# Will this change to a Trainium2 kernel pass its check?

The kernel runs 3 model parts in a row (gemma, jetmoe, whisper) on the 8 cores of one Trainium2 chip. It is written with Tile and Bass and kept as a source tree under src/, which a build step joins into one file. The check builds it, runs it in the instruction-level simulator with the race detector on, and compares the outputs with a reference. The source before the change passes.

## The change

~~~diff
--- a/src/common/plan.py
+++ b/src/common/plan.py
@@ -51,7 +51,7 @@
 DOWN_BANKS = ((0, 3), (3, 3), (6, 3), (9, 3), (12, 2), (14, 2))
 CUT_BANKS = ({"vector": 0, "scalar": 1}, {"vector": 2, "scalar": 3}, {"vector": 4}, {"scalar": 5})
 TURN_BANKS = ((6, 7), (6, 7), (0, 1), (4, 5))
-SUM_BANKS = ({"vector": 2, "scalar": 3}, {"vector": 6, "scalar": 7}, {"vector": 6}, {"scalar": 7})
+SUM_BANKS = ({"vector": 2, "scalar": 3}, {"vector": 6, "scalar": 7}, {"vector": 0}, {"scalar": 1})
 WHISPER_BANKS = {
     "b_qkv": 2, "columns": 5,
     "x_own": 3, "hT": (7, 5), "qk": 6, "v": 7, "qk_turned": 5, "qkc_turned": 7,
--- a/src/jetmoe/order.py
+++ b/src/jetmoe/order.py
@@ -7,7 +7,7 @@
 from src.common.plan import JETMOE
 from src.common.program import Layer
 from src.jetmoe.combine import collect, copy_sums, finish_sums, hand_on, send_rows, start_sums, store
-from src.jetmoe.config import BATCHES, BLOCKS_BEFORE, D, E, ND, OWN, TB
+from src.jetmoe.config import BATCHES, BLOCKS_BEFORE, D, E, N_GROUPS, ND, OWN, TB
 from src.jetmoe.dispatch import (
     evacuate_gathered, gather_tile, norm_scales, slot_scales, slot_scales_prepare, sum_squares, transpose_half,
 )
@@ -108,14 +108,16 @@
     k.rows_sent = k.ex.last_send
     yield
     k.ex.announce(shared)
+    for g in range(N_GROUPS):
+        start_sums(k, g)
     for i, groups in enumerate(BATCHES):
-        for g in groups:
-            start_sums(k, g)
         k.ex.announce(rows[i])
         for g in groups:
             finish_sums(k, g)
             copy_sums(k, g)
         hand_on(k, i)
+    k.handed_on = k.ex.last_send
+    yield
     k.ex.settle()
 def fallback(k):
     flag = k.nc.values_load(k.flag[:], min_val=0, max_val=N_CORES * E + E)
--- a/src/schedule.py
+++ b/src/schedule.py
@@ -48,6 +48,8 @@
     run(head, 1)
     run(tail, 1)
     head.send(j.rows_sent)
+    run(tail, 1)
+    head.send(j.handed_on)
     run(tail)
     run(head)
     jetmoe.fallback(j)
--- a/src/whisper/cross_kv.py
+++ b/src/whisper/cross_kv.py
@@ -4,7 +4,7 @@
 from src.common.plan import KV_BANKS
 from src.whisper.config import HF, NF, NK
 from src.whisper.vectors import vector_units
-ON_ACT = (1, 2)
+ON_ACT = (0,)
 def conflicts(pending, name):
     return pending[0] == "T" and name[0] != "T" and pending[1] == name[1]
 def kv_units(k):
--- a/src/whisper/loads.py
+++ b/src/whisper/loads.py
@@ -1,21 +1,21 @@
 from src.common.base import P
 from src.common.stream import in_steps, row, runs, tiles_of, whole
 from src.whisper.config import CW, D, IN_FLIGHT, LAST, LATE_IN_FLIGHT, NC, NF, NK, NM, UP
-def vectors(k):
-    k.space.lay(k, "first", rowsA=[2, D], b_qkv=[1, 3, CW], b_ck=[1, 320])
+def vectors(k, own):
+    k.space.lay(k, "first", rowsA=[2, D], b_qkv=[1, 3, CW], w_qkv=(3, own), b_ck=[1, 320])
     k.space.lay(k, "first", rowsB=[4, D], rowsO=[3, CW], b_cv=[1, 320], b_cq=[1, CW], b_up=[1, UP])
     def rows(tile, names):
         return [tile], [(tile[n : n + 1], row(k.ins[s][:])) for n, s in enumerate(names.split())]
     qkv = [k.b_qkv], [(k.b_qkv[:, n], row(k.ins["b_" + s][:])) for n, s in enumerate("qkv")]
-    first = [rows(k.rowsA, "g_a b_a"), qkv, rows(k.b_ck, "b_ck")]
     rest = [rows(k.rowsB, "g_c b_c g_m b_m"), rows(k.rowsO, "b_o b_co b_down")]
-    return first, [*rest, rows(k.b_cv, "b_cv"), rows(k.b_cq, "b_cq"), rows(k.b_up, "b_up")]
+    rest += [rows(k.b_cv, "b_cv"), rows(k.b_cq, "b_cq"), rows(k.b_up, "b_up")]
+    return [rows(k.rowsA, "g_a b_a"), qkv], rows(k.b_ck, "b_ck"), rest
 def load_early(k):
     ins = k.ins
     heads, own = (2, [P, 5, 320]), [P, NK, CW]
-    first, rest = vectors(k)
+    first, bias_k, rest = vectors(k, own)
     k.mem = [k.tile("first", "mem0", [P, D])]
-    k.space.lay(k, "first", w_ck=heads, w_qkv=(3, own))
+    k.space.lay(k, "first", w_ck=heads)
     k.mem += [k.tile("first", f"mem{f}", [P, D]) for f in range(1, NF)]
     k.space.lay(k, "first", w_cv=heads, w_cq=own)
     k.space.lay(k, "first", w_oO=[P, NC, CW], w_oC=[P, 2, CW])
@@ -26,14 +26,17 @@
         return k.mem[f], memr[:, f]
     def halves(tiles, src):
         return [(t, src[:, 5 * n : 5 * n + 5]) for n, t in enumerate(tiles)]
-    w_q, w_k, w_v = [(w, runs(ins["w_" + s], NK)) for w, s in zip(k.w_qkv, "qkv")]
+    w_qkv = [(w, runs(ins["w_" + s], NK)) for w, s in zip(k.w_qkv, "qkv")]
     mid = ins["w_o"][:, :].rearrange("(i r) c -> i r c", r=320)[:, 128:192].rearrange("i (s q) c -> i s (q c)", q=2)
     w_o = [([k.w_oO], [(k.w_oO[:, 0::2], wo[0:128]), (k.w_oO[:, 1::2], wo[192:320])])]
     w_o += [([k.w_oC], [(k.w_oC[:].rearrange("p q c -> p (q c)"), mid)])]
     w_cq = (k.w_cq, runs(ins["w_cq"], NK))
-    k.stream.load("whisper_k", [*first, *(whole(*load) for load in (mem(0), *halves(k.w_ck, wck)))])
-    k.frame_loads = [*(whole(*load) for load in (mem(1), mem(2), w_q, w_k, w_v)), *w_o, *rest]
+    k.stream.load("whisper_qkv", [*first, *(whole(*load) for load in w_qkv)])
+    k.k_loads = [bias_k, *(whole(*load) for load in (mem(0), *halves(k.w_ck, wck)))]
+    k.frame_loads = [*(whole(*load) for load in (mem(1), mem(2))), *w_o, *rest]
     k.next_loads = [whole(*load) for load in (mem(3), mem(4), mem(5), w_cq, *halves(k.w_cv, wcv))]
+def load_k(k, after):
+    k.stream.load("whisper_k", k.k_loads, after=after)
 def load_frames(k, after):
     k.stream.load("whisper_frames", k.frame_loads, after=after)
 def load_next(k):
--- a/src/whisper/order.py
+++ b/src/whisper/order.py
@@ -14,7 +14,7 @@
 from src.whisper.cross_query import (
     cross_q, cross_q_products, cross_q_tiles, cross_qc_tile, fold_cq, spread_cq, swap_cq,
 )
-from src.whisper.loads import load_early, load_frames, load_last, load_late, load_next
+from src.whisper.loads import load_early, load_frames, load_k, load_last, load_late, load_next
 from src.whisper.mlp import exchange_partials, final_residual, fold_up, gather_output, mlp, reduce_columns
 from src.whisper.plan import core_registers, remote_tiles
 from src.whisper.project import co_projection, o_projection, residual, residual_columns
@@ -36,24 +36,24 @@
     k.remote = remote_tiles(k)
     load_early(k)
     rows_sent = yield
-    load_frames(k, rows_sent)
+    load_k(k, rows_sent)
     k.nc.scalar.preload_act_table_set("natural_log_exp_and_others")
     make_zeros(k, "first")
-    keep_warm(k, 9, 7)
     core_registers(k)
     constants(k)
     k.background = Background(k, kv_units(k), conflicts)
     k.lnA, out = feature_columns(k, k.rowsA, "early", "lnA", "columns", F32)
     out()
     qkv_bias(k)
+    keep_warm(k, 5, 7)
     k.ex = Exchange(k.net, [tile[:] for tile in k.remote], sends=20, lanes=1, tally=True)
+    handed_on = yield
+    load_frames(k, handed_on)
     k.ex.everyone(k.hello[:], k.second[:], repeat="R p q -> S (R p) q")
-    k.background.run("T00 T01 k_bias K00a K01a K00b K01b")
+    k.background.run("T00 T01 k_bias")
     k.background.settle()
     yield
     k.ex.settle()
-    k.background.run("T10 T11 T20 K10 K11")
-    k.background.settle()
 def connect(k, handed):
     (x,) = handed.columns(D)
     k.x = x[0:T, :]
@@ -64,7 +64,7 @@
     ln1_normalize(k)
     load_late(k, after=k.mark["x"])
     ln1_transpose(k)
-    warm(4, 4)
+    run("K00 K01")
     out = residual_columns(k)
     project_qkv(k, 0)
     project_qkv(k, 1)
@@ -75,11 +75,11 @@
     drip(k)
     project_qkv(k, 2)
     self_transposes(k)
-    run("M0 T21")
+    run("T10 T11 T20")
     self_scores(k, 0)
     self_scores(k, 1)
     evacuate_v(k)
-    run("T30 K20 K21 T31")
+    run("K10 K11 M0 T21")
     warm(1, 0)
     self_softmax(k, 0)
     self_softmax(k, 1)
@@ -88,14 +88,14 @@
     self_mix(k, (0, 1))
     gather_mixO(k)
     drip(k)
-    run("T40")
+    run("T30 K20 K21")
     self_transposes_c(k)
-    run("K30")
+    run("T31 T40")
     self_scores(k, 2)
     self_softmax(k, 2)
-    run("K31")
+    run("K30")
     self_mix_transpose(k, (2,))
-    warm(1, 4)
+    warm(1, 0)
     self_mix(k, (2,))
     gather_mixC(k)
     drip(k, 2)
@@ -103,7 +103,7 @@
     run = k.background.run
     row_tables(k)
     late_constants(k)
-    run("own")
+    run("own K31")
     k.background.settle()
     k.res1 = residual(k, k.xb, 4, 0, "res1")
     o_projection(k, lambda: run("T41 M2"), lambda: run("norms"))
--- a/src/whisper/vectors.py
+++ b/src/whisper/vectors.py
@@ -63,7 +63,7 @@
             nc.tensor.matmul(ps[:, n : n + 1], lhsT=k.b_ck[:, 192 * n : 192 * n + 128], rhs=one, start=True, stop=True)
         for lo in (0, 64):
             nc.tensor.matmul(ps[lo : lo + 64, 2:3], lhsT=k.b_ck[:, 128:192], rhs=one, start=True, stop=True)
-        return lambda: copy(nc, "vector", k.b_ckf[:], ps[:])
+        return lambda: copy(nc, "scalar", k.b_ckf[:], ps[:])
     def norms():
         k.lnB, out = feature_columns(k, k.rowsB, "work", "lnB", bank())
         return out
~~~

## Review

The change moves the order of the JetMoE tail and the Whisper head in src/schedule.py, so this read asks how the generators head and tail are stepped and what each send hands over.

~~~text
$ cat -n src/schedule.py | sed -n '1,80p'
1	from src.common.steps import run
2	from src.gemma import order as gemma
3	from src.jetmoe import order as jetmoe
4	from src.whisper import order as whisper
5	def run_layers(program):
6	    with program.tc.manual_schedule():
7	        g, j, w = gemma.Gemma(program), jetmoe.Jetmoe(program), whisper.Whisper(program)
8	        gemma.attention(g)
9	        gemma.first_group(g)
10	        gemma_to_jetmoe(g, j)
11	        jetmoe.before_routed(j)
12	        jetmoe.routed(j)
13	        jetmoe_to_whisper(j, w)
14	        whisper.self_attention(w)
15	        whisper.self_output(w)
16	        whisper.cross_attention(w)
17	        whisper.cross_mixing(w)
18	        whisper.cross_output(w, stores=lambda: jetmoe.collected(j))
19	def gemma_to_jetmoe(g, j):
20	    mlp, tail = gemma.other_groups(g), gemma.output(g, first=jetmoe.D)
21	    run(mlp, 1)
22	    jetmoe.begin(j)
23	    run(mlp)
24	    jetmoe.route(j, 0)
25	    run(tail, 1)
26	    jetmoe.prefetch(j, after=g.hidden_sent)
27	    jetmoe.receive(j, gemma.handed(g))
28	    for t in range(3):
29	        run(tail, 1)
30	        if t == 0:
31	            jetmoe.load_routed(j, 1)
32	        else:
33	            jetmoe.route(j, t)
34	    run(tail, 1)
35	    jetmoe.tile_ahead(j, 0, between=lambda: run(tail, 1))
36	    jetmoe.tile_ahead(j, 1)
37	    run(tail, 1)
38	    jetmoe.load_routed(j, 2, after=g.last_sum)
39	    jetmoe.last_tiles(j)
40	    run(tail)
41	    jetmoe.connect(j)
42	    for t in range(4):
43	        gemma.store(g, t)
44	    jetmoe.load_shared_down(j)
45	    jetmoe.load_routed(j, 3)
46	def jetmoe_to_whisper(j, w):
47	    head, tail = whisper.prepare(w), jetmoe.combine(j)
48	    run(head, 1)
49	    run(tail, 1)
50	    head.send(j.rows_sent)
51	    run(tail)
52	    run(head)
53	    jetmoe.fallback(j)
54	    whisper.connect(w, jetmoe.handed(j))
55	    jetmoe.open_root(j)
56	    w.drips += jetmoe.collections(j)
~~~

The read showed head stepped once, tail once, head.send, then tail and head run out, with jetmoe.fallback after both at line 53. This read asks what src/jetmoe/order.py does around combine and fallback, before the change.

~~~text
$ cat -n src/jetmoe/order.py | sed -n '60,139p'
60	    transpose_half(k, b, 1, "scalar")
61	    gather_tile(k, b)
62	def last_tiles(k):
63	    sum_squares(k, 0)
64	    gather_tile(k, 2)
65	    transpose_half(k, 2, 0, "vector")
66	    transpose_half(k, 2, 1, "scalar")
67	    sum_squares(k, 1)
68	    norm_scales(k, 0)
69	    gather_tile(k, 3)
70	    for b in (2, 3):
71	        sum_squares(k, b)
72	    for h in range(2):
73	        transpose_half(k, 3, h, "vector")
74	    norm_scales(k, 1)
75	def connect(k):
76	    remote = [k.hs_all[:], k.sx[0:OWN, :], k.x_next[:], *(tile[:] for tile in k.y_recv)]
77	    k.ex = Exchange(k.net, remote, sends=3 + len(BATCHES) + 2, lanes=len(BATCHES) + 1)
78	def before_routed(k):
79	    shared_products(k, 0)
80	    hs = [shared_activate(k, 0)]
81	    shared_products(k, 1)
82	    slot_scales_prepare(k)
83	    slot_scales(k)
84	    hs.append(shared_activate(k, 1))
85	    evacuate_gathered(k, (ND - 1,))
86	    shared_products(k, 2)
87	    shared_turn(k, 0, hs[0])
88	    evacuate_gathered(k, range(0, 4))
89	    shared_turn(k, 1, hs[1])
90	    hs.append(shared_activate(k, 2))
91	    evacuate_gathered(k, range(4, BLOCKS_BEFORE))
92	    shared_products(k, 3)
93	    shared_turn(k, 2, hs[2])
94	def routed(k):
95	    p = k.pipe
96	    keep_own_rows(k)
97	    gate_section(k, p)
98	    sent = shared_gather_send(k)
99	    load_window_starts(k)
100	    up_start_section(k, p)
101	    for arrival in sent:
102	        k.ex.announce(arrival)
103	    up_section(k, p)
104	    down_section(k, p)
105	def combine(k):
106	    shared = shared_rows_exchange(k)
107	    rows = [send_rows(k, i) for i in range(len(BATCHES))]
108	    k.rows_sent = k.ex.last_send
109	    yield
110	    k.ex.announce(shared)
111	    for i, groups in enumerate(BATCHES):
112	        for g in groups:
113	            start_sums(k, g)
114	        k.ex.announce(rows[i])
115	        for g in groups:
116	            finish_sums(k, g)
117	            copy_sums(k, g)
118	        hand_on(k, i)
119	    k.ex.settle()
120	def fallback(k):
121	    flag = k.nc.values_load(k.flag[:], min_val=0, max_val=N_CORES * E + E)
122	    with k.tc.If(flag > 0):
123	        recompute_dense(k)
124	def open_root(k):
125	    k.ex_root = Exchange(k.net, [k.y[:]], sends=len(BATCHES) * TB, lanes=len(BATCHES), stream="root")
126	def collections(k):
127	    return [lambda i=i, b=b: collect(k, i, b) for b in range(TB) for i in range(len(BATCHES))]
128	def collected(k):
129	    k.ex_root.root_arrived([k.y[:]])
130	    look_back(k.nc, [k.y])
131	    return [lambda _, b=b: store(k, b) for b in range(TB)]
132	def handed(k):
133	    return Handed([k.x_next[:]])
~~~

combine yields once at line 109, then starts, finishes and hands on per batch in lines 111 to 118. This read asks how the sums are started, finished and copied in src/jetmoe/combine.py and which banks they take.

~~~text
$ cat -n src/jetmoe/combine.py | sed -n '1,80p'
1	from src.common.base import P, SP, ts
2	from src.common.evacuate import copy
3	from src.common.handover import spread_rows
4	from src.common.matmul import accumulate
5	from src.common.plan import SUM_BANKS
6	from src.jetmoe.config import batch_columns, BATCHES, GROUPS, in_batch, OWN, TB
7	def send_rows(k, i):
8	    pattern = "R (S r) u f -> S (R r) u f"
9	    return k.ex.scatter(k.y_recv[i][:], k.y_send[i][:], pattern, announce=False, lane=i > 0)
10	def sum_places(g):
11	    width, (_, at) = GROUPS[g][1] * P // len(SUM_BANKS[g]), in_batch(g)
12	    for n, (name, b) in enumerate(SUM_BANKS[g].items()):
13	        yield slice(at + n * width, at + (n + 1) * width), b, name
14	def start_sums(k, g):
15	    at = batch_columns(in_batch(g)[0]).start
16	    for cols, b, _ in sum_places(g):
17	        k.sums[b] = k.bank(b, [OWN, cols.stop - cols.start])
18	        sx = k.sx[:, at + cols.start : at + cols.stop]
19	        accumulate(k.nc, k.sums[b][:], [(k.pair[:], sx)], stop=False, skip_group_check=True)
20	def finish_sums(k, g):
21	    rows = k.y_recv[in_batch(g)[0]]
22	    for cols, b, _ in sum_places(g):
23	        pairs = [(k.weigh[:, u, :], rows[:, u, cols]) for u in range(2)]
24	        accumulate(k.nc, k.sums[b][:], pairs, start=False, skip_group_check=True)
25	def copy_sums(k, g):
26	    for cols, b, name in sum_places(g):
27	        copy(k.nc, name, k.mine[in_batch(g)[0]][:, cols], k.sums[b][:])
28	def hand_on(k, i):
29	    spread_rows(k.ex, k.x_next, k.mine[i][0 : OWN // TB, :], batch_columns(i))
30	def collect(k, i, b):
31	    cols, own = batch_columns(i), OWN // TB
32	    k.ex_root.root(
33	        lambda rank: [(k.y[ts(rank, own), b, cols], k.mine[i][ts(b, own), :])], [k.y[:]], own=True, wait=False
34	    )
35	def store(k, b):
36	    for _, rank in k.net.peers.arms([SP]):
37	        if not rank:
38	            k.stream.store([(k.out[ts(b, P), :], k.y[:, b, :])])
~~~

The sums take the banks of SUM_BANKS through k.bank. This read asks what src/common/plan.py gives for the banks and memory that the change touches.

~~~text
$ cat -n src/common/plan.py | sed -n '1,80p'
1	from src.common.arena import check_apart
2	CONST = (210688, 2304)
3	GEMMA = {
4	    "h2": (0, 18432),
5	    "hid0": (18432, 18432),
6	    "hid1": (36864, 18432),
7	    "hid2": (55296, 18432),
8	    "hid3": (73728, 18432),
9	    "wo": (92160, 9216),
10	    "wr": (101376, 9216),
11	    "w0": (110592, 24576),
12	    "w1": (135168, 24576),
13	    "w2": (159744, 24576),
14	    "keep": (184320, 26368),
15	}
16	GEMMA_Y = (162176, 18432)
17	JETMOE = {
18	    "ring": (0, 90112),
19	    "hs_all": (90112, 11264),
20	    "mine2": (105472, 1024),
21	    "mine0": (159744, 1536),
22	    "xT": (110592, 16384),
23	    "recv": (126976, 8192),
24	    "rows": (135168, 8064),
25	    "ws": (143232, 11264),
26	    "early": (154496, 5248),
27	    "x": (162176, 18432),
28	    "late": (180608, 3712),
29	    "keep": (184320, 23808),
30	    "next": (208128, 2560),
31	}
32	DENSE = {"w": (110592, 24576), "hid": (143232, 11264), "x": (188416, 19712)}
33	WHISPER = {
34	    "remote": (0, 32768),
35	    "first": (32768, 57344),
36	    "memT": (90112, 15360),
37	    "late": (106496, 28672),
38	    "early": (135168, 8064),
39	    "wide": (143232, 15744),
40	    "work": (180608, 27520),
41	    "x": (208128, 2560),
42	}
43	GEMMA_BANKS = {
44	    "xT": (0, 1, 6), "rot": 7, "k": 2, "v": 3, "q": (4, 5),
45	    "scores": 6, "turned": 1, "mix": 7,
46	    "gain": (2, 3), "y": (2, 3), "row_y": 1, "row_x": 1, "sum_y": 0, "sum_x": 6, "x1T": 0, "r2": 6,
47	    "w_gate": (4, 2), "w_up": (5, 3),
48	    "w_gate_piped": (0, 2, 4), "w_up_piped": (1, 3, 5),
49	    "y2": (6, 5), "row_z": (0, 0, 0, 1), "sum_z": (7, 2, 7, 0),
50	}
51	DOWN_BANKS = ((0, 3), (3, 3), (6, 3), (9, 3), (12, 2), (14, 2))
52	CUT_BANKS = ({"vector": 0, "scalar": 1}, {"vector": 2, "scalar": 3}, {"vector": 4}, {"scalar": 5})
53	TURN_BANKS = ((6, 7), (6, 7), (0, 1), (4, 5))
54	SUM_BANKS = ({"vector": 2, "scalar": 3}, {"vector": 6, "scalar": 7}, {"vector": 6}, {"scalar": 7})
55	WHISPER_BANKS = {
56	    "b_qkv": 2, "columns": 5,
57	    "x_own": 3, "hT": (7, 5), "qk": 6, "v": 7, "qk_turned": 5, "qkc_turned": 7,
58	    "self_scores": (6, 5, 7), "self_P": 6, "self_mix": 5,
59	    "project": (5, 6), "gram": 7,
60	    "memT": (0, 1),
61	    "cq_rows": 0, "cq_gb": 5, "cq": 7, "cq_turned": 7, "cqc": 5,
62	    "scores": (0, 3), "P": (0, 1, 3, 4), "norm": 0, "mix": 2, "mix_c": 5,
63	    "up_gb": 4, "x2_turned": 7, "up": (0, 1, 2, 3, 4), "ln3": 6, "down": (7, 5, 0), "reduce": 4,
64	}
65	KV_BANKS = [2, 3, 4]
66	KV_BANKS_BESIDE_SCORES = [6, 7]
67	check_apart([JETMOE[r] for r in ("ws", "early", "late")], [GEMMA[r] for r in ("hid0", "h2", "wo")])
68	check_apart([WHISPER[r] for r in ("first", "memT", "early")], [JETMOE[r] for r in ("recv", "ws", "keep")])
69	check_apart([JETMOE[r] for r in ("mine0", "mine2")], [*DENSE.values(), *(WHISPER[r] for r in WHISPER)])
70	check_apart([WHISPER[r] for r in ("remote", "first", "memT", "early")], DENSE.values())
71	check_apart([JETMOE["x"], JETMOE["next"]], [*DENSE.values(), *(WHISPER[r] for r in WHISPER if r != "x")])
72	assert GEMMA_Y == JETMOE["x"] and JETMOE["next"] == WHISPER["x"]
~~~

src/common/plan.py line 65 gives KV_BANKS 2, 3, 4 and line 56 gives b_qkv bank 2. This read asks how prepare, connect and self_attention stand in src/whisper/order.py before the change.

~~~text
$ cat -n src/whisper/order.py | sed -n '24,103p'
24	)
25	from src.whisper.vectors import constants, feature_columns, late_constants, more_constants, qkv_bias, row_tables
26	class Whisper(Layer):
27	    def __init__(self, program):
28	        super().__init__(program, "whisper", Space(program.arena, "whisper", WHISPER, WHISPER_BANKS))
29	        self.mark = {}
30	        self.oT = None
31	        self.drips = []
32	def drip(k, n=1):
33	    for _ in range(min(n, len(k.drips))):
34	        k.drips.pop(0)()
35	def prepare(k):
36	    k.remote = remote_tiles(k)
37	    load_early(k)
38	    rows_sent = yield
39	    load_frames(k, rows_sent)
40	    k.nc.scalar.preload_act_table_set("natural_log_exp_and_others")
41	    make_zeros(k, "first")
42	    keep_warm(k, 9, 7)
43	    core_registers(k)
44	    constants(k)
45	    k.background = Background(k, kv_units(k), conflicts)
46	    k.lnA, out = feature_columns(k, k.rowsA, "early", "lnA", "columns", F32)
47	    out()
48	    qkv_bias(k)
49	    k.ex = Exchange(k.net, [tile[:] for tile in k.remote], sends=20, lanes=1, tally=True)
50	    k.ex.everyone(k.hello[:], k.second[:], repeat="R p q -> S (R p) q")
51	    k.background.run("T00 T01 k_bias K00a K01a K00b K01b")
52	    k.background.settle()
53	    yield
54	    k.ex.settle()
55	    k.background.run("T10 T11 T20 K10 K11")
56	    k.background.settle()
57	def connect(k, handed):
58	    (x,) = handed.columns(D)
59	    k.x = x[0:T, :]
60	    k.nc.scalar.preload_act_table_set("natural_log_exp_and_others")
61	    load_next(k)
62	def self_attention(k):
63	    run, warm = k.background.run, partial(keep_warm, k)
64	    ln1_normalize(k)
65	    load_late(k, after=k.mark["x"])
66	    ln1_transpose(k)
67	    warm(4, 4)
68	    out = residual_columns(k)
69	    project_qkv(k, 0)
70	    project_qkv(k, 1)
71	    out()
72	    more_constants(k)
73	    evacuate_qk(k)
74	    swap_c(k)
75	    drip(k)
76	    project_qkv(k, 2)
77	    self_transposes(k)
78	    run("M0 T21")
79	    self_scores(k, 0)
80	    self_scores(k, 1)
81	    evacuate_v(k)
82	    run("T30 K20 K21 T31")
83	    warm(1, 0)
84	    self_softmax(k, 0)
85	    self_softmax(k, 1)
86	    self_mix_transpose(k, (0, 1))
87	    warm(1, 0)
88	    self_mix(k, (0, 1))
89	    gather_mixO(k)
90	    drip(k)
91	    run("T40")
92	    self_transposes_c(k)
93	    run("K30")
94	    self_scores(k, 2)
95	    self_softmax(k, 2)
96	    run("K31")
97	    self_mix_transpose(k, (2,))
98	    warm(1, 4)
99	    self_mix(k, (2,))
100	    gather_mixC(k)
101	    drip(k, 2)
102	def self_output(k):
103	    run = k.background.run
~~~

This read asks in which order the units T, K, M and V of src/whisper/cross_kv.py must run, and what ON_ACT selects.

~~~text
$ cat -n src/whisper/cross_kv.py | sed -n '1,80p'
1	from src.common.base import ALU, BF16, F32, P, ts
2	from src.common.evacuate import copy, shifted
3	from src.common.matmul import accumulate, turn
4	from src.common.plan import KV_BANKS
5	from src.whisper.config import HF, NF, NK
6	from src.whisper.vectors import vector_units
7	ON_ACT = (1, 2)
8	def conflicts(pending, name):
9	    return pending[0] == "T" and name[0] != "T" and pending[1] == name[1]
10	def kv_units(k):
11	    nc = k.nc
12	    k.space.lay(k, "memT", memT=[P, NK, HF])
13	    k.space.lay(k, "remote", kn=[P, 2 * HF], kco=[P, HF], vn=[P, NF, 320])
14	    k.space.lay(k, "remote", F32, b_ckf=[P, 3])
15	    k.kv_banks = list(KV_BANKS)
16	    def bank():
17	        k.kv_banks.append(k.kv_banks.pop(0))
18	        return k.kv_banks[-1]
19	    def frames(f):
20	        return slice(128 * f, 128 * f + 128)
21	    def transpose(f, half):
22	        def unit():
23	            pt = k.bank("memT", [P, 5, 128], BF16, turn=half)
24	            blocks = [k.mem[f][:, 5 * half + a :: NK] for a in range(5)]
25	            k.last = turn(nc, [pt[:, a, :] for a in range(5)], blocks, k.const.ident)
26	            dst = k.memT[:, 5 * half : 5 * half + 5, frames(f)]
27	            return lambda: copy(nc, "scalar" if half or f in ON_ACT else "vector", dst, pt[:])
28	        return unit
29	    def k_heads(f, n):
30	        cell = {}
31	        dst, bias = k.kn[:, HF * n + 128 * f : HF * n + 128 * f + 128], k.b_ckf[:, n : n + 1]
32	        cols = slice(192 * n, 192 * n + 128)
33	        def multiply(half):
34	            pairs = [(k.w_ck[half][:, a, cols], k.memT[:, 5 * half + a, frames(f)]) for a in range(5)]
35	            k.last = accumulate(nc, cell["ps"][:], pairs, start=half == 0, stop=half == 1)
36	        def first():
37	            cell["ps"] = k.bank(bank(), [P, 128])
38	            multiply(0)
39	        def second():
40	            multiply(1)
41	            return lambda: shifted(nc, "scalar" if n or f in ON_ACT else "vector", dst, cell["ps"][:], bias)
42	        def whole():
43	            first()
44	            return second()
45	        return first, second, whole
46	    def k_middle(f):
47	        def unit():
48	            ps = k.bank(bank(), [P, 128])
49	            for a in range(NK):
50	                for b in range(2):
51	                    nc.tensor.matmul(
52	                        ps[ts(b, 64), :], lhsT=k.w_ck[a // 5][:, a % 5, 128:192], rhs=k.memT[:, a, frames(f + b)],
53	                        start=a == 0, stop=a == NK - 1,
54	                    )
55	            def out():
56	                for b in range(2):
57	                    shifted(nc, "scalar", k.kco[0:64, frames(f + b)], ps[ts(b, 64), :], k.b_ckf[ts(b, 64), 2:3])
58	            return out
59	        return unit
60	    def v_frames(f):
61	        cell = {}
62	        def multiply(half):
63	            pairs = [(k.memT[:, 5 * half + a, frames(f)], k.w_cv[half][:, a, :]) for a in range(5)]
64	            k.last = accumulate(nc, cell["ps"][:], pairs, start=half == 0, stop=half == 1)
65	        def first():
66	            cell["ps"] = k.bank(bank(), [P, 320])
67	            multiply(0)
68	        def second():
69	            ps = cell["ps"]
70	            multiply(1)
71	            return lambda: nc.vector.tensor_tensor(out=k.vn[:, f, :], in0=ps[:], in1=k.b_cvb[:], op=ALU.add)
72	        return [first, second]
73	    k_bias, norms, own, v_bias = vector_units(k, bank)
74	    units = dict(k_bias=k_bias, norms=norms, own=own, v_bias=v_bias)
75	    for f in range(NF):
76	        v = v_frames(f)
77	        for n in range(2):
78	            units[f"T{f}{n}"] = transpose(f, n)
79	            for part, unit in zip(("a", "b", ""), k_heads(f, n)):
80	                units[f"K{f}{n}{part}"] = unit
~~~

Possible hazards are bank 0 and 1 sharing with memT, b_ckf still unwritten, Exchange counts and queue order. This read asks what qkv_bias, feature_columns, constants and the k_bias unit of src/whisper/vectors.py allocate, read and write, and on which engines.

~~~text
$ cat -n src/whisper/vectors.py | sed -n '1,80p'
1	import concourse.bass as bass
2	from src.common.base import ALU, AX, BF16, F32, P
3	from src.common.constants import diagonal, select, up_to_diagonal
4	from src.common.evacuate import copy
5	from src.common.matmul import spread_row
6	from src.whisper.config import CW, EPS, NA, NB, NK, T, TC
7	def constants(k):
8	    nc = k.nc
9	    k.mask = k.tile("first", "mask", [T, T])
10	    up_to_diagonal(nc.gpsimd, k.mask[:])
11	    k.second = k.tile("first", "second", [1, 2])
12	    nc.vector.memset(k.second[:, 0:1], 0.0)
13	    nc.vector.memset(k.second[:, 1:2], 1.0)
14	    k.eps = k.tile("first", "eps", [P, 1], F32)
15	    nc.vector.memset(k.eps[:], EPS)
16	    k.space.lay(k, "first", QA=[P, 120], QB=[P, 120], QC=[P, 120])
17	    for t in (k.QA, k.QB, k.QC):
18	        nc.vector.memset(t[:], 0.0)
19	def more_constants(k):
20	    nc = k.nc
21	    k.every16 = k.tile("first", "every16", [P, 16])
22	    with nc.allow_low_precision("sums of one 1 and zeros"):
23	        nc.vector.tensor_reduce(
24	            out=k.every16[:], in_=k.const.ident[:].rearrange("p (r s) -> p s r", s=16), axis=AX.X, op=ALU.add
25	        )
26	def late_constants(k):
27	    for t in (k.kco, k.kcr):
28	        k.nc.gpsimd.memset(t[64:128, :], 0.0)
29	    k.mark["cleared"] = k.nc.gpsimd.memset(k.OUT[:], 0.0)
30	def row_tables(k):
31	    pool = k.nc.gpsimd
32	    k.space.lay(k, "first", sel=[120, 2, 128], tok=[120, 2, T], tokC=[120, TC])
33	    pool.memset(k.sel[:], 1.0)
34	    pool.memset(k.tok[:], 0.0)
35	    pool.memset(k.tokC[:], 0.0)
36	    for j, n in enumerate((NA, NB)):
37	        select(pool, k.sel[:, j, 0:64], ALU.is_ge, 0.0, n - 1, -1, 0)
38	        select(pool, k.sel[:, j, 64:128], ALU.is_ge, 0.0, -n, 1, 0)
39	        cols = k.tok[:, j, 0:NA] if j == 0 else k.tok[:, j, NA:T]
40	        diagonal(pool, cols)
41	        diagonal(pool, cols, n)
42	    diagonal(pool, k.tokC[:], 2 * NB)
43	def qkv_bias(k):
44	    ps = k.bank("b_qkv", [T, 3, CW])
45	    spread_row(k.nc, ps[:], k.b_qkv[:], k.const)
46	    k.b_qkvb = k.tile("early", "b_qkv_bc", [T, 3, CW])
47	    copy(k.nc, "scalar", k.b_qkvb[:], ps[:])
48	def feature_columns(k, rows, region, name, bank, dtype=BF16):
49	    nc, n = k.nc, rows.shape[0]
50	    ps = k.bank(bank, [P, NK, n])
51	    for a in range(NK):
52	        nc.tensor.matmul(ps[:, a, :], lhsT=rows[:, a::NK], rhs=k.const.ident[:n, :n], start=True, stop=True)
53	    cols = k.tile(region, name, [P, NK, n], dtype)
54	    return cols, lambda: copy(nc, "vector", cols[:], ps[:])
55	def own_columns(k, m):
56	    return bass.ds(k.col0 + m, CW // 2, 2)
57	def vector_units(k, bank):
58	    nc = k.nc
59	    def k_bias():
60	        ps = k.bank(bank(), [P, 3])
61	        one = k.const.ones[0:1, 0:1]
62	        for n in range(2):
63	            nc.tensor.matmul(ps[:, n : n + 1], lhsT=k.b_ck[:, 192 * n : 192 * n + 128], rhs=one, start=True, stop=True)
64	        for lo in (0, 64):
65	            nc.tensor.matmul(ps[lo : lo + 64, 2:3], lhsT=k.b_ck[:, 128:192], rhs=one, start=True, stop=True)
66	        return lambda: copy(nc, "vector", k.b_ckf[:], ps[:])
67	    def norms():
68	        k.lnB, out = feature_columns(k, k.rowsB, "work", "lnB", bank())
69	        return out
70	    def own():
71	        ps = k.bank(bank(), [80, 2, 7])
72	        for m in range(2):
73	            nc.tensor.matmul(
74	                ps[:, m, 0:4], lhsT=k.rowsB[:, own_columns(k, m)], rhs=k.const.ident[:4, :4], start=True, stop=True
75	            )
76	            nc.tensor.matmul(ps[:, m, 4:7], lhsT=k.rowsO[:, m::2], rhs=k.const.ident[:3, :3], start=True, stop=True)
77	        k.own = k.tile("work", "own", [80, 2, 7], F32)
78	        return lambda: copy(nc, "vector", k.own[:], ps[:])
79	    def v_bias():
80	        ps = k.bank(bank(), [P, 320])
~~~

k_bias writes b_ckf on vector at line 66 of vectors.py. This grep asks in which files Background, Exchange, Stream and keep_warm are defined, and where last_send and rows_sent are used.

~~~text
$ grep -rnE 'class (Background|Exchange|Stream|Layer|Net|Network)|def (keep_warm|run|turn|accumulate|look_back|spread_row|make_zeros|load|everyone|announce|settle|scatter|core_registers|remote_tiles)\b|last_send|rows_sent|import Exchange|import Background|_sent\b' src
src/jetmoe/order.py:3:from src.common.exchange import Exchange
src/jetmoe/order.py:108:    k.rows_sent = k.ex.last_send
src/jetmoe/routed.py:12:    def run(self, order, before=()):
src/whisper/order.py:4:from src.common.exchange import Exchange
src/whisper/order.py:8:from src.common.steps import Background
src/whisper/order.py:38:    rows_sent = yield
src/whisper/order.py:39:    load_frames(k, rows_sent)
src/whisper/project.py:56:    k.mark[name + "s"] = k.ex.last_send
src/whisper/plan.py:3:def remote_tiles(k):
src/whisper/plan.py:12:def core_registers(k):
src/schedule.py:26:    jetmoe.prefetch(j, after=g.hidden_sent)
src/schedule.py:50:    head.send(j.rows_sent)
src/gemma/order.py:3:from src.common.exchange import Exchange
src/gemma/order.py:149:    k.hidden_sent = next(products[0])
src/common/stream.py:59:class Stream:
src/common/stream.py:62:    def load(self, name, loads, after=None, flight=SLOTS, **how):
src/common/steps.py:1:def run(steps, count=None):
src/common/steps.py:17:class Background:
src/common/steps.py:21:    def run(self, names, load=1):
src/common/steps.py:29:    def settle(self):
src/common/matmul.py:3:def accumulate(nc, out, pairs, start=True, stop=True, raises=None, **how):
src/common/matmul.py:20:def turn(nc, outs, blocks, ident, raises=None):
src/common/matmul.py:36:def spread_row(nc, out, row, const):
src/common/matmul.py:38:def make_zeros(k, region, columns=512):
src/common/matmul.py:41:def keep_warm(k, n, bank):
src/common/exchange.py:7:class Net:
src/common/exchange.py:14:class Exchange:
src/common/exchange.py:36:    def _sent(self, lane, count, sources):
src/common/exchange.py:41:    def last_send(self):
src/common/exchange.py:43:    def everyone(self, dst, src, announce=True, lane=True, **pattern):
src/common/exchange.py:47:        self._sent(lane, self.nc.gpsimd.remote_dma_broadcast_local_sem_inc, [src])
src/common/exchange.py:51:    def scatter(self, dst, src, pattern, **how):
src/common/exchange.py:56:    def announce(self, arrival):
src/common/exchange.py:74:        self._sent(lane, EVERY_ENGINE, [src for _, src in every])
src/common/exchange.py:110:    def settle(self):
src/common/program.py:17:class Layer:
src/common/ordering.py:7:def look_back(nc, tiles):
src/build.py:158:def load(name):
~~~

The grep pointed to src/common/exchange.py for Net and Exchange, and last_send is at line 41. This read asks which semaphores each Exchange counts and where waits are placed.

~~~text
$ cat -n src/common/exchange.py | sed -n '1,80p'
1	import concourse.bass as bass
2	from concourse.kernels.custom_comms import collective
3	from src.common.base import ALL, ALU
4	from src.common.peers import Peers
5	RING = 51
6	EVERY_ENGINE = 16
7	class Net:
8	    def __init__(self, tc):
9	        self.tc, self.nc, self.peers, self.opened = tc, tc.nc, Peers(tc), 0
10	    def block(self, buffers, slots, stream):
11	        n = slots if self.opened else RING
12	        self.opened += 1
13	        return self.tc.collective(replica_groups=ALL, shared_outs=list(buffers), sems=n, stream=stream)
14	class Exchange:
15	    def __init__(self, net, buffers, sends, lanes, stream=None, tally=False):
16	        self.tc, self.nc, self.peers = net.tc, net.nc, net.peers
17	        self.block = net.block(buffers, sends + lanes, stream)
18	        self.cc = self.block.__enter__()
19	        slots = list(self.cc.sems)[-(sends + lanes) :]
20	        self.arrivals, self.lanes, self.tally = slots[:sends], slots[sends:], tally
21	        self.unread = []
22	        self.to_root = []
23	        self.at_root = []
24	    def _lane(self, wanted=True):
25	        if not wanted:
26	            return None
27	        lane = self.lanes.pop(0)
28	        self.lanes.append(lane)
29	        while not self.tally and any(u[0] is lane for u in self.unread):
30	            self._settle_oldest()
31	        return lane
32	    def _close(self):
33	        if self.block is not None:
34	            self.block.__exit__(None, None, None)
35	            self.block = None
36	    def _sent(self, lane, count, sources):
37	        self._close()
38	        if lane is not None:
39	            self.unread.append((lane, count, sources))
40	    @property
41	    def last_send(self):
42	        return self.cc.last_trigger
43	    def everyone(self, dst, src, announce=True, lane=True, **pattern):
44	        arrived, lane = self.arrivals.pop(0), self._lane(lane)
45	        how = {} if lane is None else {"local_sem": lane}
46	        inc = self.cc.remote_dma_broadcast_einops(dst, src, remote_sem=arrived, **how, **pattern)
47	        self._sent(lane, self.nc.gpsimd.remote_dma_broadcast_local_sem_inc, [src])
48	        if announce:
49	            self.announce((arrived, inc, [dst]))
50	        return arrived, inc, [dst]
51	    def scatter(self, dst, src, pattern, **how):
52	        return self.everyone(dst, src, rearrange=pattern, **how)
53	    def gather(self, dst, src):
54	        free = " ".join("abcd"[: len(src.shape) - 1])
55	        return self.everyone(dst, src, repeat=f"R p {free} -> S p R {free}")
56	    def announce(self, arrival):
57	        sem, inc, buffers = arrival
58	        self.cc.wait_inc(sem, inc, acquire=buffers)
59	    def _transfer(self, to, mask, pieces, arrived):
60	        pieces = [([src], [bass.Dst(dst, rid=to.rid, pnc=to.pnc, write_sem=arrived.sem)]) for dst, src in pieces]
61	        return bass.RemoteDMATransfer(dma_engine_mask=mask, pieces=pieces, alu_op=bass.HOSTGEN_ALU_COPY)
62	    def pair(self, moves):
63	        arrived, lane = self.arrivals.pop(0), self._lane()
64	        share = EVERY_ENGINE // len(moves(0))
65	        for arm, rank in self.peers.arms():
66	            transfers = []
67	            for n, (flip, pieces) in enumerate(moves(rank % 2)):
68	                to, mask = self.peers.reach(arm, rank ^ flip)
69	                mine = sum(1 << e for e in range(n * share, (n + 1) * share))
70	                assert mask & mine == mine, (arm.logical, mask)
71	                transfers.append(self._transfer(to, mine, pieces, arrived))
72	            self.cc.remote_dma_fused(transfers, local_sem=lane)
73	        every = [piece for parity in range(2) for _, pieces in moves(parity) for piece in pieces]
74	        self._sent(lane, EVERY_ENGINE, [src for _, src in every])
75	        self.announce((arrived, EVERY_ENGINE, [dst for dst, _ in every]))
76	    def root(self, pieces, buffers, lane=True, own=False, wait=True):
77	        arrived, lane = self.arrivals.pop(0), self._lane(lane)
78	        if lane is not None:
79	            self.to_root.append((lane, [src for _, src in pieces(0)]))
80	        for arm, rank in self.peers.arms():
~~~

Exchange opens a collective at construction and closes it at the first send. After the change JetMoE sends and waits while the Whisper block is open. This read asks how src/common/steps.py runs the Background units and when it forces pending copies.

~~~text
$ cat -n src/common/steps.py | sed -n '1,45p'
1	def run(steps, count=None):
2	    while count is None or count > 0:
3	        try:
4	            next(steps)
5	        except StopIteration:
6	            return
7	        if count is not None:
8	            count -= 1
9	def play(*steps):
10	    for step in steps:
11	        if callable(step):
12	            step()
13	        elif isinstance(step, tuple):
14	            run(*step)
15	        else:
16	            run(step)
17	class Background:
18	    def __init__(self, k, units, conflicts):
19	        self.k, self.units, self.conflicts = k, units, conflicts
20	        self.copy_out, self.pending, self.loads = None, "", []
21	    def run(self, names, load=1):
22	        for name in names.split():
23	            assert not (self.pending and self.conflicts(self.pending, name)), (self.pending, name)
24	            copy_out = self.units.pop(name)()
25	            self.settle()
26	            self.copy_out, self.pending = copy_out, name
27	            for _ in range(min(load, len(self.loads))):
28	                self.loads.pop(0)(self.k.last)
29	    def settle(self):
30	        if self.copy_out:
31	            self.copy_out()
32	        self.copy_out, self.pending = None, ""
33	    def load_rest(self, instruction):
34	        while self.loads:
35	            self.loads.pop(0)(instruction)
~~~

Bank 2, 3, 4 rotation keeps distinct live banks. This read asks when kn, K31 and the KV banks are next used after src/whisper/order.py line 102.

~~~text
$ cat -n src/whisper/order.py | sed -n '102,160p'
102	def self_output(k):
103	    run = k.background.run
104	    row_tables(k)
105	    late_constants(k)
106	    run("own")
107	    k.background.settle()
108	    k.res1 = residual(k, k.xb, 4, 0, "res1")
109	    o_projection(k, lambda: run("T41 M2"), lambda: run("norms"))
110	    drip(k)
111	    run("K40 T50 T51 K41 K50 K51 M4 v_bias")
112	    fold_cq(k)
113	def value(k, f):
114	    k.background.run("V%d0 V%d1" % (f, f))
115	    k.background.settle()
116	    swap_v(k, f, f + 1)
117	def cross_attention(k):
118	    bg, run = k.background, k.background.run
119	    bg.settle()
120	    swap_k(k, 0, 4)
121	    swap_k(k, 4, 6)
122	    drip(k, 2)
123	    cross_q_products(k)
124	    spread_cq(k)
125	    cross_q(k)
126	    run("V00 V01 V10 V11")
127	    swap_cq(k)
128	    drip(k)
129	    cross_q_tiles(k)
130	    bg.settle()
131	    k.kv_banks[:] = KV_BANKS_BESIDE_SCORES
132	    k.res2 = residual(k, k.x1f, 5, 2, "res2", more=6)
133	    swap_v(k, 0, 2)
134	    drip(k, 2)
135	    cross_scores(k, 0)
136	    cross_qc_tile(k)
137	    cross_softmax(k, 0)
138	    value(k, 2)
139	    drip(k)
140	    cross_scores(k, 1)
141	    cross_softmax(k, 1)
142	    k.nc.scalar.preload_act_table_set("gelu_apprx_tanh_and_others")
143	    value(k, 3)
144	    drip(k)
145	    value(k, 4)
146	    cross_norm(k, 0)
147	    value(k, 5)
148	def cross_mixing(k):
149	    for g in range(2):
150	        for j in range(2):
151	            cross_transpose(k, j, g)
152	    keep_warm(k, 1, 6)
153	    cross_mix(k, [(g, f) for g in range(2) for f in range(4)] + [(0, 4), (1, 4)])
154	    cross_norm(k, 1)
155	    cross_spread(k)
156	    keep_warm(k, 1, 6)
157	    cross_mix(k, [(0, 5), (1, 5)], last=True)
158	    cross_out(k)
159	    gather_cmix(k)
160	def cross_output(k, stores):
~~~

This read asks whether GROUPS and BATCHES in src/jetmoe/config.py give four groups and sums that fit one bank each.

~~~text
$ cat -n src/jetmoe/config.py | sed -n '1,50p'
1	from src.common.base import cut, EIGHT, N_CORES, P
2	T = 512
3	TB = T // P
4	D = 2048
5	NEXT_D = 1280
6	ND = D // P
7	E = 8
8	F = 2816
9	NF = F // P
10	FS = 1408
11	FSL = FS // N_CORES
12	FSA, FSB = P, FSL - P
13	OWN = T // N_CORES
14	EPS = 1e-5
15	CAP = 168
16	WIN = 32
17	STRIDE = 170
18	PER_BANK = 3
19	N_BANKS = 8
20	UNIT = 2048
21	PIECE = 2 * UNIT
22	N_PIECES = ND * F // PIECE
23	BLOCKS_PER_PIECE = PIECE // P
24	RING = 11
25	UP_START = 10
26	BLOCKS_BEFORE = 11
27	GROUPS = ((0, 6), (6, 6), (12, 2), (14, 2))
28	N_GROUPS = len(GROUPS)
29	BATCHES = ((0,), (1,), (2, 3))
30	DOWN = (
31	    [(r, 2, 0, 16) for r in range(0, 16, 2)]
32	    + [(16, 3, 0, 6), (19, 3, 0, 6)]
33	    + [(16, 3, 6, 6), (19, 3, 6, 6)]
34	    + [(16, 3, 12, 4), (19, 2, 12, 4), (21, 1, 12, 4)]
35	)
36	SPENT_FROM = len(DOWN) - RING
37	RING_PARTS = (0, 2, 6, RING, 2 * N_PIECES + len(DOWN))
38	BESIDE = dict(dmas=4, flight=6)
39	COMPLETE = (9, 11, 14, 14)
40	SEND_BEHIND = COMPLETE[1]
41	FSJ = FSL // 16
42	DSL = D // N_CORES
43	def batch_columns(i):
44	    first, (last, n) = GROUPS[BATCHES[i][0]][0], GROUPS[BATCHES[i][-1]]
45	    return slice(first * P, (last + n) * P)
46	def batch_width(i):
47	    return batch_columns(i).stop - batch_columns(i).start
48	def in_batch(g):
49	    i = next(i for i, groups in enumerate(BATCHES) if g in groups)
50	    return i, GROUPS[g][0] * P - batch_columns(i).start
~~~

The last reads put K31 before the swap_k lines 120 and 121 of src/whisper/order.py and gave four GROUPS of 6, 6, 2, 2 blocks. Not opened are the definitions of swap_k and spread_rows and the rest of the collective code. Does the changed kernel pass the check?

## Verdict

1. The change starts the four JetMoE sums together, delays hello and whisper_frames behind hand_on, splits the Whisper loads and moves K and T units.
2. Sums: SUM_BANKS gives 2, 3, 6, 7, 0, 1, six separate keys of k.sums. T00, T01 and k_bias allocate banks 0, 1, 2 after copy_sums in program order. keep_warm (bank 7) stands before start_sums. Closed for the order of allocation.
3. KV banks: the rotation gives k_bias 2, K00 3, K01 4, K10 2, K11 3, M0 4, K20 2, K21 3, K30 4, own 2, K31 3. K01 waits in bank 4 while x_own uses 3. The last warm call of self_attention moves to bank 0, whose T40 was copied out when K30 ran; K30 holds 4. Closed.
4. T units: Background.settle copies each T out before a K or M of its frame; T21 is settled by T30 before K20. b_ckf is settled in prepare. K31 precedes swap_k. Closed.
5. Collectives: the Whisper block opens at the same point but stays open while JetMoE waits and sends. The entry conditions were not read. This weighs most and stays open, likely harmless, since no wait on SP or Pool was seen to form a cycle.

Forecast: passes.

## The check

~~~text
tile_stack_gemma_jetmoe_whisper.py: 50 modules, 3112 lines
Relative error of output 0 in the simulator: 7.891e-03
Relative error of output 1 in the simulator: 8.938e-03
Relative error of output 2 in the simulator: 1.003e-02
1 passed
~~~

## What the pass rests on

The check passed with relative errors 7.891e-03, 8.938e-03 and 1.003e-02. The choice that weighs is a bank that a pending copy still holds. How does docs/trainium-docs/programming-models/02-tile.md describe tiles placed at an offset over a tile that is still read later?

~~~text
$ grep -rnE 'offset=|potentially conflicting' docs/trainium-docs/programming-models/02-tile.md
(library or docs, not printed)
~~~

This grep asks whether lib/concourse/bass.py holds a matmul that checks the sizes of out and rhs.

~~~text
$ grep -rnE 'def matmul|moving.*(shape|size)|matmul.*(mismatch|must match|shape)' lib/concourse/bass.py
(library or docs, not printed)
~~~

Line 48 of 02-tile.md says that a placed tile's first write waits for the last use of the earlier tile on its bytes; the matmul grep did not show a size check. How is k.sums created, and who indexes it?

~~~text
$ grep -rnE '\bsums\b|SUM_BANKS' src
src/jetmoe/owners.py:18:    sums = k.tile("early", "sums", [P, 2], F32)
src/jetmoe/owners.py:19:    sum_experts(k, sums[:], both, 2, "sums")
src/jetmoe/owners.py:21:    pool.tensor_copy(k.mine_total[:], sums[:, 0:1])
src/jetmoe/owners.py:23:    pool.tensor_copy(k.own_before[:], sums[:, 1:2].to_broadcast([P, OWN]))
src/jetmoe/plan.py:36:    k.pipe, k.sums = Pipeline(k), {}
src/jetmoe/combine.py:5:from src.common.plan import SUM_BANKS
src/jetmoe/combine.py:11:    width, (_, at) = GROUPS[g][1] * P // len(SUM_BANKS[g]), in_batch(g)
src/jetmoe/combine.py:12:    for n, (name, b) in enumerate(SUM_BANKS[g].items()):
src/jetmoe/combine.py:17:        k.sums[b] = k.bank(b, [OWN, cols.stop - cols.start])
src/jetmoe/combine.py:19:        accumulate(k.nc, k.sums[b][:], [(k.pair[:], sx)], stop=False, skip_group_check=True)
src/jetmoe/combine.py:24:        accumulate(k.nc, k.sums[b][:], pairs, start=False, skip_group_check=True)
src/jetmoe/combine.py:27:        copy(k.nc, name, k.mine[in_batch(g)[0]][:, cols], k.sums[b][:])
src/whisper/vectors.py:22:    with nc.allow_low_precision("sums of one 1 and zeros"):
src/common/peers.py:10:        sums = {
src/common/peers.py:14:        (self.root_increments,) = sums
src/common/plan.py:54:SUM_BANKS = ({"vector": 2, "scalar": 3}, {"vector": 6, "scalar": 7}, {"vector": 0}, {"scalar": 1})
~~~

The grep showed k.sums as a dictionary, made in src/jetmoe/plan.py line 36 and indexed by bank in combine.py lines 17, 19, 24 and 27. Does the kernel fail once groups 2 and 3 return to banks 6 and 7, with keys kept separate per group?

SUM_BANKS gives groups 2 and 3 banks 0 and 1, so all six sums can be open together. With banks 6 and 7 again, and k.sums keyed by group and bank so that no handle is lost, start_sums of group 2 takes bank 6 while group 1 still has its finish_sums and copy_sums ahead. A placed tile's first write waits for the last use of the earlier tile, but the manual order puts group 2's matmul before group 1's finishing matmuls on PE. The two should wait for each other for ever, and Tile's scheduler should refuse the kernel.

~~~diff
--- a/src/common/plan.py
+++ b/src/common/plan.py
@@ -51,7 +51,7 @@
 DOWN_BANKS = ((0, 3), (3, 3), (6, 3), (9, 3), (12, 2), (14, 2))
 CUT_BANKS = ({"vector": 0, "scalar": 1}, {"vector": 2, "scalar": 3}, {"vector": 4}, {"scalar": 5})
 TURN_BANKS = ((6, 7), (6, 7), (0, 1), (4, 5))
-SUM_BANKS = ({"vector": 2, "scalar": 3}, {"vector": 6, "scalar": 7}, {"vector": 0}, {"scalar": 1})
+SUM_BANKS = ({"vector": 2, "scalar": 3}, {"vector": 6, "scalar": 7}, {"vector": 6}, {"scalar": 7})
 WHISPER_BANKS = {
     "b_qkv": 2, "columns": 5,
     "x_own": 3, "hT": (7, 5), "qk": 6, "v": 7, "qk_turned": 5, "qkc_turned": 7,
--- a/src/jetmoe/combine.py
+++ b/src/jetmoe/combine.py
@@ -14,17 +14,17 @@
 def start_sums(k, g):
     at = batch_columns(in_batch(g)[0]).start
     for cols, b, _ in sum_places(g):
-        k.sums[b] = k.bank(b, [OWN, cols.stop - cols.start])
+        k.sums[g, b] = k.bank(b, [OWN, cols.stop - cols.start])
         sx = k.sx[:, at + cols.start : at + cols.stop]
-        accumulate(k.nc, k.sums[b][:], [(k.pair[:], sx)], stop=False, skip_group_check=True)
+        accumulate(k.nc, k.sums[g, b][:], [(k.pair[:], sx)], stop=False, skip_group_check=True)
 def finish_sums(k, g):
     rows = k.y_recv[in_batch(g)[0]]
     for cols, b, _ in sum_places(g):
         pairs = [(k.weigh[:, u, :], rows[:, u, cols]) for u in range(2)]
-        accumulate(k.nc, k.sums[b][:], pairs, start=False, skip_group_check=True)
+        accumulate(k.nc, k.sums[g, b][:], pairs, start=False, skip_group_check=True)
 def copy_sums(k, g):
     for cols, b, name in sum_places(g):
-        copy(k.nc, name, k.mine[in_batch(g)[0]][:, cols], k.sums[b][:])
+        copy(k.nc, name, k.mine[in_batch(g)[0]][:, cols], k.sums[g, b][:])
 def hand_on(k, i):
     spread_rows(k.ex, k.x_next, k.mine[i][0 : OWN // TB, :], batch_columns(i))
 def collect(k, i, b):
~~~

Deadlock at the build: Tile's scheduler should report a wait for a tile slot or release in a PSUM bank, 6 or 7, with the matmul of group 2 or 3 blocked, before any core runs.

~~~text
tile_stack_gemma_jetmoe_whisper.py: 50 modules, 3112 lines
E   concourse.bass_interp.DeadlockException: Deadlock detected!
E   Tile jetmoe_6_135_7101 (needed by I-7102, InstMatmult from src/common/matmul.py:6) is waiting for a slot of tag 'offset=12288 bytes=2048 bufs=1 align_bytes=32' of pool 'psum' (bufs=1); all of that tag's slots are held by jetmoe_6_133_7097.
E   If the tiles on a line above must be live at the same time, raise bufs= for their tag or give some of them another tag.
E   If tiles on the same bytes must be live at the same time, give one of them other bytes, for example with offset= or a larger ring window.
Core 0 deadlocked waiting for tile slot jetmoe_6_135_7101 (space=PSUM, bytes=262144, tag=Some("offset=12288 bytes=2048 bufs=1 align_bytes=32_psum_98")) in I-7102
(cores stuck: [0]; every core's waits and its program are in check.log)
1 failed
~~~

## Why

The changed combine in src/jetmoe/order.py calls start_sums for all four groups before the first finish_sums. SUM_BANKS in src/common/plan.py now gives those groups six different PSUM banks, 2, 3, 6, 7, 0 and 1, and the check passed. With groups 2 and 3 back on banks 6 and 7, and k.sums keyed by group and bank, Tile's scheduler refused the build: jetmoe_6_135_7101, needed by a matmul, waited for the slot at offset 12288 held by jetmoe_6_133_7097. The runs do not isolate the reordered Whisper units, the split loads or the Whisper collective. In these runs, starting a sum in a bank whose earlier sum still had its finish and copy ahead deadlocked the build; separate banks held, as did copying first in the old source.

Read before the verdict: src/schedule.py:1-80, src/jetmoe/order.py:60-139, src/jetmoe/combine.py:1-80, src/common/plan.py:1-80, src/whisper/order.py:24-103, src/whisper/cross_kv.py:1-80, src/whisper/vectors.py:1-80, src/common/exchange.py:1-80, src/common/steps.py:1-45, src/whisper/order.py:102-160, src/jetmoe/config.py:1-50.
